# Will this change to a Trainium2 kernel pass its check?

The kernel runs 3 model parts in a row (beit, qwen317, starcoder3) on the 8 cores of one Trainium2 chip. It is written with Tile and Bass and kept as a source tree under src/, which a build step joins into one file. The check builds it, runs it in the instruction-level simulator with the race detector on, and compares the outputs with a reference. The source before the change passes.

## The change

~~~diff
--- a/src/beit/load.py
+++ b/src/beit/load.py
@@ -2,7 +2,7 @@
 from src.beit.config import ORDER, SLOT, TILES
 from src.common.consts import VECS, column
 from src.common.kit import ADD, MUL
-WQKV, BV, TOEP, WO, WUP, FILL, WDOWN, END = 2, 8, 9, 10, 12, 13, 17, 18
+WQKV, BV, TOEP, WO, WUP, FILL, WDOWN, END = 2, 8, 9, 10, 12, 13, 20, 22
 X = (0, 1, 5, 6, 7)
 SEMS = ("b_pre", "b_ga", "b_own")
 OWN = 7 * 16
@@ -27,7 +27,8 @@
     for dst, src in out:
         k.nc.sync.dma_start(out=dst, in_=src).then_inc(k.sem["b_own"], 16)
 def down_load(k):
-    return [(k.sb("b_wdown")[:], rows(k, "beit_w_down"), MIXED)]
+    down = rows(k, "beit_w_down")
+    return [(k.sb("b_wdown")[:, m : m + 2, :], down[:, m : m + 2, :], MIXED) for m in (0, 2)]
 def by_eight(w):
     return w.rearrange("(p j) c -> p j c", j=8)
 def gains(k, engine):
--- a/src/beit/mlp.py
+++ b/src/beit/mlp.py
@@ -33,7 +33,8 @@
     g = int(a >= EARLY)
     t = a - GROUPS[g][0]
     if a == 0:
-        stream.landed(k, nc, load.WDOWN)
+        for n in (0, 1):
+            stream.landed(k, nc, load.WDOWN + n)
         nc.wait_ge(s["o_d"], RESIDUAL + 2 * TILES)
     for n in halves:
         beit, qwen = (("d_ed", "x_ed"), ("d_ea", "x_ea"))[n]
--- a/src/common/mlp.py
+++ b/src/common/mlp.py
@@ -37,7 +37,8 @@
     def part(c, m0, m1):
         for m in range(m0, m1):
             if c == 0 and a == 0:
-                stream.landed(k, nc, M.down_load + m)
+                for p in range(M.down_loads):
+                    stream.landed(k, nc, M.down_load + M.down_loads * m + p)
             bank = FIRST_BANK if c == 0 else 4 + c % 4
             mm = nc.matmul(k.bank(bank), k.sb("m_hid")[:, a, m, :], columns(k.sb(M.down)[:, m, :], M, c), start=m == 0, stop=m == 5)
         if m1 == 6:
--- a/src/common/stream.py
+++ b/src/common/stream.py
@@ -1,16 +1,21 @@
 from src.common.sems import RING
 RUN = 1024
+DEPTH = 3
 def names():
     return [f"ring{n}" for n in range(RING)]
-def issue(k, loads, first, first_short=1 << 30):
+def issue(k, loads, first, beside=False):
     sp = k.nc.sync
     for n, (out, src, credit) in enumerate(loads, first):
-        if n >= RING:
-            sp.wait_ge(k.sem[f"ring{n % RING}"], 16 * (n // RING))
-        long = n >= first_short and len(src.shape) == 2 and src.shape[1] > RUN
+        before = n - (DEPTH if beside else RING)
+        if before >= 0:
+            landed(k, sp, before)
+        long = beside and len(src.shape) == 2 and src.shape[1] > RUN
         for name, count in credit or ():
             sp.wait_ge(k.sem[name], count)
         sp.dma_start(out=out, in_=src, max_dma_last_dim=RUN if long else None).then_inc(k.sem[f"ring{n % RING}"], 16)
 def landed(k, engine, n):
     engine.wait_ge(k.sem[f"ring{n % RING}"], 16 * (n // RING + 1))
+def all_landed(k, engine, n):
+    for m in range(n - RING + 1, n + 1):
+        landed(k, engine, m)
 
--- a/src/qwen/load.py
+++ b/src/qwen/load.py
@@ -2,25 +2,27 @@
 from src.common.kit import MUL
 WQ = FILL
 WKV = WQ + 1
-WO = BEIT_END + 1
-WDOWN = WO + 3
-GATE_UP = (WKV + 2, BEIT_END, WO + 1, WO + 2)
+UP = BEIT_END + 4
+WO = UP + 8
+WDOWN = WO + 2
 END = WDOWN + 6
 SEMS = ("q_small_in", "q_gain")
 def projection(k, name, lo, n, credits):
     return k.sb("q_wqkv")[:, :, lo : lo + n], rows(k, f"qwen317_w_{name}"), credits
-def gate_up(k, n, half, credits):
-    at = slice(half * 8, half * 8 + 8)
+def gate_up(k, n, pair, credits):
+    at = slice(pair * 2, pair * 2 + 2)
     return k.sb("q_wgu")[:, at, n, :], rows(k, f"qwen317_w_{('gate', 'up')[n]}")[:, at, :], credits
 def first_loads(k):
-    out = [projection(k, "q", 0, 256, None), projection(k, "k", 256, 128, None), projection(k, "v", 384, 128, None), gate_up(k, 0, 0, None)]
+    out = [projection(k, "q", 0, 256, None), projection(k, "k", 256, 128, None), projection(k, "v", 384, 128, None)]
+    out += [gate_up(k, 0, t, None) for t in range(4)]
     assert len(out) == BEIT_WDOWN - FILL
     return out
 def loads(k):
-    normed, handed, added, joined = (("h_in1", 16),), (("y_in1", 16), ("ss_in1", 16)), (("o_in0", 16),), (("h2_in0", 16),)
-    out = [gate_up(k, 0, 1, MIXED), (k.sb("q_wo")[:], rows(k, "qwen317_w_o"), normed), gate_up(k, 1, 0, handed), gate_up(k, 1, 1, handed)]
+    handed, added, joined = (("y_in0", 16),), (("o_in0", 16),), (("h2_in0", 16),)
+    out = [gate_up(k, 0, t, MIXED) for t in range(4, 8)] + [gate_up(k, 1, t, handed) for t in range(8)]
+    out += [(k.sb("q_wo")[:, g, :], rows(k, "qwen317_w_o")[:, g, :], handed) for g in range(2)]
     down = rows(k, "qwen317_w_down")
-    out += [(k.sb("q_wdown")[:, m, :], down[:, m, :], (handed, added, joined)[m // 2]) for m in range(6)]
+    out += [(k.sb("q_wdown")[:, m, :], down[:, m, :], added if m < 2 else joined) for m in range(6)]
     assert len(out) == END - BEIT_END
     return out
 def small_sp(k):
--- a/src/qwen/mlp.py
+++ b/src/qwen/mlp.py
@@ -6,13 +6,12 @@
 from src.qwen.config import FT
 class M:
     arrived, gathered, input, tiles, order = "h2_in", "q_h2_all", "q_hx", FT, 0
-    down, down_load, part, recv = "q_wdown", load.WDOWN, "q_part", "q_recv"
+    down, down_load, down_loads, part, recv = "q_wdown", load.WDOWN, 1, "q_part", "q_recv"
     unit, half, first, chunks, blocks, sent = 0, 0, 0, 4, None, 32
 def up_pe(k, u, at=None):
     nc, s, a, c = k.nc.tensor, k.sem, u // CHUNKS, u % CHUNKS
     if u == 0:
-        for n in load.GATE_UP:
-            stream.landed(k, nc, n)
+        stream.all_landed(k, nc, load.WO - 1)
         nc.wait_ge(s["root"], ROOT_QMLP + 1)
     if u >= 2:
         nc.wait_ge(s["m_h"], u - 1)
--- a/src/qwen/oproj.py
+++ b/src/qwen/oproj.py
@@ -9,7 +9,8 @@
 def pe(k, a, c0=0, c1=4):
     nc, s = k.nc.tensor, k.sem
     if a == 0 and c0 == 0:
-        stream.landed(k, nc, load.WO)
+        for n in (0, 1):
+            stream.landed(k, nc, load.WO + n)
     nc.wait_ge(s["q_me"], a + 1)
     if a:
         nc.wait_ge(s["x_ed"], 2)
--- a/src/sections/first.py
+++ b/src/sections/first.py
@@ -148,6 +148,6 @@
     stream.issue(k, q_load.first_loads(k), b_load.FILL)
     q_load.small_sp(k)
     consts.loads(k, k.nc.sync, 2)
-    stream.issue(k, b_load.down_load(k), b_load.WDOWN)
-    stream.issue(k, q_load.loads(k), b_load.END, b_load.END)
+    stream.issue(k, b_load.down_load(k), b_load.WDOWN, True)
+    stream.issue(k, q_load.loads(k), b_load.END, True)
 
--- a/src/sections/second.py
+++ b/src/sections/second.py
@@ -22,8 +22,8 @@
     s_mlp.up_pe(k, 0)
     s_norm.rows_pe(k, 0)
     s_mlp.up_pe(k, 1, {12: lambda: mlp.turn_pe(k, S, 0)})
-    s_mlp.up_pe(k, 2, {4: lambda: s_norm.sum_pe(k, 1), 12: lambda: mlp.turn_pe(k, S, 1), 20: lambda: s_norm.total_pe(k, 1)})
-    mlp.down_pe(k, S, 0)
+    s_mlp.up_pe(k, 2, {12: lambda: mlp.turn_pe(k, S, 1), 16: lambda: s_norm.sum_pe(k, 1)})
+    mlp.down_pe(k, S, 0, {0: lambda: s_norm.total_pe(k, 1)})
     s_norm.rows_pe(k, 1)
 def act(k):
     k.warm("Silu", 3)
@@ -101,7 +101,7 @@
     s_mlp.bias_pool(k, 1)
 def sp(k):
     sp = k.nc.sync
-    stream.issue(k, s_load.loads(k), s_load.WUP, s_load.WUP)
+    stream.issue(k, s_load.loads(k), s_load.WUP, True)
     for name, count in (("m_ed", 7), ("m_ea", 7), ("f_p", 6)):
         sp.wait_ge(k.sem[name], count)
     sp.nop().then_inc(k.sem["end2"], 1)
--- a/src/star/load.py
+++ b/src/star/load.py
@@ -2,24 +2,25 @@
 from src.common.mlp import CHUNKS
 from src.qwen.load import END as QWEN_END
 WUP = QWEN_END
-GROUP = 4
-BUP = WUP + 6
+GROUP, PARTS = 2, 3
+BUP = WUP + 12
 BDOWN = BUP + 1
 WDOWN = BDOWN + 1
-END = WDOWN + 2 * CHUNKS
+END = WDOWN + 2 * CHUNKS * PARTS
 def loads(k):
     out, up = [], rows(k, "starcoder3_w_up")
-    summed, normed, added = (("o_in1", 16), ("x_o", 8), ("p_sent", 32)), (("h2_in1", 16),), (("p_in0", 16),)
-    for n in range(6):
+    for n in range(12):
         at = slice(n * GROUP, (n + 1) * GROUP)
-        out.append((k.sb("s_wup")[:, at, :], up[:, at, :], (summed, summed, normed, normed, normed, added)[n]))
+        out.append((k.sb("s_wup")[:, at, :], up[:, at, :], (("o_in1", 16), ("x_o", 8), ("p_sent", 32))))
     out.append((k.sb("s_bup")[0:1, :], k.ins["starcoder3_b_up"][:].unsqueeze(0), (("m_o", 8),)))
     bias = k.ins["starcoder3_b_down"][:].rearrange("(j c) -> j c", j=8)
     out.append((k.sb("s_bd")[:], bias.unsqueeze(0).to_broadcast([16, 8, 384]), None))
     down = rows(k, "starcoder3_w_down")
-    windows = added, added, (("h3_in0", 16),), (("p_in1", 16),), (("m_u", 6),), None
+    windows = (("p_in0", 16),), (("h3_in0", 16),), (("m_u", 6),)
     for m in range(2 * CHUNKS):
-        out.append((k.sb("s_wdown")[:, m, :], down[:, m, :], windows[m]))
+        for n in range(PARTS):
+            at = slice(n * 1024, (n + 1) * 1024)
+            out.append((k.sb("s_wdown")[:, m, at], down[:, m, at], windows[m // 2]))
     assert len(out) == END - WUP
     return out
 
--- a/src/star/mlp.py
+++ b/src/star/mlp.py
@@ -14,7 +14,7 @@
     return min(n, 1), slice(lo * CHUNK_X, hi * CHUNK_X), BANK[n]
 class M:
     arrived, gathered, input, tiles, order = "h3_in", "s_h_all", "s_hx", FT, 8
-    down, down_load, part, recv = "s_wdown", load.WDOWN, "s_part", "s_recv"
+    down, down_load, down_loads, part, recv = "s_wdown", load.WDOWN, load.PARTS, "s_part", "s_recv"
     unit, half, first, chunks, blocks, sent = 6, 2, 8, 6, BLOCKS, 64
     before = 4
 def order_dve(k, a):
~~~

## Review

The diff moves star down weight credits, ring numbers and the place of s_norm.sum_pe and s_norm.total_pe in src/sections/second.py. Starting from the names in the diff: where are the tiles s_wup, s_wdown, s_bd, q_wgu, q_wo, q_wdown, b_wdown placed, and how many ring semaphores does RING give?

~~~text
$ grep -rnE 's_wup|s_wdown|s_bd\b|s_bup|q_wgu|q_wo\b|q_wdown|b_wdown|RING\b|MIXED' src
src/qwen/mlp.py:9:    down, down_load, part, recv = "q_wdown", load.WDOWN, "q_part", "q_recv"
src/qwen/mlp.py:23:        mm = nc.matmul(k.bank(u % 2), k.sb(f"q_hx{a}")[:, j, :], k.sb("q_wgu")[:, j, :, c * CHUNK : (c + 1) * CHUNK], start=j == 0, stop=j == FT - 1)
src/qwen/plan.py:6:    weights, end = stack(W2, ("q_wqkv", (128, 16, 512), BF), ("q_wo", (128, 2, 2048), BF), ("q_wgu", (128, 16, 2, 768), BF), ("q_wdown", (128, 6, 2048), BF))
src/qwen/load.py:1:from src.beit.load import END as BEIT_END, FILL, MIXED, WDOWN as BEIT_WDOWN, rows
src/qwen/load.py:14:    return k.sb("q_wgu")[:, at, n, :], rows(k, f"qwen317_w_{('gate', 'up')[n]}")[:, at, :], credits
src/qwen/load.py:21:    out = [gate_up(k, 0, 1, MIXED), (k.sb("q_wo")[:], rows(k, "qwen317_w_o"), normed), gate_up(k, 1, 0, handed), gate_up(k, 1, 1, handed)]
src/qwen/load.py:23:    out += [(k.sb("q_wdown")[:, m, :], down[:, m, :], (handed, added, joined)[m // 2]) for m in range(6)]
src/qwen/oproj.py:23:            mm = nc.matmul(k.bank(4 + c), k.sb("q_mixT")[:, a, g, :], k.sb("q_wo")[:, g, c * 512 : (c + 1) * 512], start=g == 0, stop=g == 1)
src/sections/third.py:5:USED = ("spread", "ident", "ones", "m_hid", "m_tok", "s_hx1", "s_bup", "s_wup", "s_wdown", "s_part", "s_recv", "s_res", *FIRST_USED)
src/common/stream.py:1:from src.common.sems import RING
src/common/stream.py:4:    return [f"ring{n}" for n in range(RING)]
src/common/stream.py:8:        if n >= RING:
src/common/stream.py:9:            sp.wait_ge(k.sem[f"ring{n % RING}"], 16 * (n // RING))
src/common/stream.py:13:        sp.dma_start(out=out, in_=src, max_dma_last_dim=RUN if long else None).then_inc(k.sem[f"ring{n % RING}"], 16)
src/common/stream.py:15:    engine.wait_ge(k.sem[f"ring{n % RING}"], 16 * (n // RING + 1))
src/common/sems.py:1:RING = 6
src/beit/mlp.py:47:            mm = nc.matmul(k.bank(PAIR[a] + n), k.sb(f"b_hidT{g}")[:, m, t * 128 : (t + 1) * 128], k.sb("b_wdown")[:, m, n * 512 : (n + 1) * 512], start=m == 0, stop=m == MT - 1)
src/beit/plan.py:6:                       ("b_wup", (128, 8, 512), BF), ("b_wdown", (128, 4, 1024), BF))
src/beit/load.py:9:MIXED = (("a_in", 80),)
src/beit/load.py:30:    return [(k.sb("b_wdown")[:], rows(k, "beit_w_down"), MIXED)]
src/star/mlp.py:17:    down, down_load, part, recv = "s_wdown", load.WDOWN, "s_part", "s_recv"
src/star/mlp.py:37:    nc.matmul(ps, k.sb("ones")[0:1, :], k.sb("s_bup")[0:1, c * CHUNK : (c + 1) * CHUNK], start=True, stop=False)
src/star/mlp.py:44:        mm = nc.matmul(ps, k.sb(f"s_hx{a}")[:, j, :], k.sb("s_wup")[:, j, c * CHUNK : (c + 1) * CHUNK], start=False, stop=j == FT - 1)
src/star/mlp.py:55:    nc.tensor_tensor(k.sb("s_res")[:, a, :], k.sb("s_xr")[:, a, :], k.sb("s_bd")[:], ADD).then_inc(s["z_b"], 1)
src/star/plan.py:6:    up, end = stack(W1, ("s_wup", (128, 24, 768), BF), ("s_bd", (128, 384), BF), ("s_res", (128, 2, 384), F32),
src/star/plan.py:9:    down, end = stack(W2, ("s_wdown", (128, 6, 3072), BF), ("s_y2", (128, 2, 384), BF))
src/star/plan.py:13:    small, end = stack(ACTS + 58_880, ("s_bup", (1, 768), BF), ("s_t", (128, 2, 256), F32))
src/star/load.py:15:        out.append((k.sb("s_wup")[:, at, :], up[:, at, :], (summed, summed, normed, normed, normed, added)[n]))
src/star/load.py:16:    out.append((k.sb("s_bup")[0:1, :], k.ins["starcoder3_b_up"][:].unsqueeze(0), (("m_o", 8),)))
src/star/load.py:18:    out.append((k.sb("s_bd")[:], bias.unsqueeze(0).to_broadcast([16, 8, 384]), None))
src/star/load.py:22:        out.append((k.sb("s_wdown")[:, m, :], down[:, m, :], windows[m]))
~~~

The grep showed s_wdown stacked from W2 (src/star/plan.py:9), s_wup and s_bd from W1 (line 6), and RING = 6. From src/star/mlp.py:44: which ring numbers does the star up projection wait for, and where do its hooks run?

~~~text
$ cat -n src/star/mlp.py | sed -n '1,62p'
1	from src.common import exchange, stream
2	from src.common.consts import column
3	from src.common.kit import ACT, ADD, MUL
4	from src.common.mlp import CHUNK, CHUNKS, ordered
5	from src.star import load
6	from src.star.config import FT, WRAP
7	SEMS = ("z_b", "z_p", "z_y")
8	REMOTE = ("y2_in0", "y2_in1", "y2_in2", "y2_in3")
9	BLOCKS, CHUNK_X = 8, 64
10	PIECES = ((0, 6), (0, 3), (3, 5), (5, 6))
11	BANK = (3, 3, 0, 1)
12	def piece(n):
13	    lo, hi = PIECES[n]
14	    return min(n, 1), slice(lo * CHUNK_X, hi * CHUNK_X), BANK[n]
15	class M:
16	    arrived, gathered, input, tiles, order = "h3_in", "s_h_all", "s_hx", FT, 8
17	    down, down_load, part, recv = "s_wdown", load.WDOWN, "s_part", "s_recv"
18	    unit, half, first, chunks, blocks, sent = 6, 2, 8, 6, BLOCKS, 64
19	    before = 4
20	def order_dve(k, a):
21	    nc, s = k.nc.vector, k.sem
22	    nc.wait_ge(s[f"{M.arrived}{a}"], exchange.LANDED)
23	    if a:
24	        nc.wait_ge(s["p_sent"], M.sent)
25	    for j in range(FT):
26	        out = k.sb(f"{M.input}{a}")[:, j, :].rearrange("p (r q) -> p r q", q=16)
27	        src = k.sb(f"{M.gathered}{a}")[:, :, j % WRAP * 16 : j % WRAP * 16 + 16]
28	        op = nc.tensor_scalar(out, src, column(k, "starcoder3_g_m", j), column(k, "starcoder3_b_m", j), MUL, ADD)
29	        if j % 4 == 3:
30	            op.then_inc(s["m_o"], 1)
31	def up_pe(k, u, at=None):
32	    nc, s, a, c, n = k.nc.tensor, k.sem, u // CHUNKS, u % CHUNKS, M.unit + u
33	    if u == 0:
34	        stream.landed(k, nc, load.BUP)
35	    nc.wait_ge(s["m_h"], n - 1)
36	    ps = k.bank(n % 2)[:, 0:CHUNK]
37	    nc.matmul(ps, k.sb("ones")[0:1, :], k.sb("s_bup")[0:1, c * CHUNK : (c + 1) * CHUNK], start=True, stop=False)
38	    for j in range(FT):
39	        ordered(k, M, a, j)
40	        if u == 0 and j % load.GROUP == 0:
41	            stream.landed(k, nc, load.WUP + j // load.GROUP)
42	        if at and j in at:
43	            at[j]()
44	        mm = nc.matmul(ps, k.sb(f"s_hx{a}")[:, j, :], k.sb("s_wup")[:, j, c * CHUNK : (c + 1) * CHUNK], start=False, stop=j == FT - 1)
45	    mm.then_inc(s["m_u"], 1)
46	def up_act(k, u):
47	    nc, s, n = k.nc.scalar, k.sem, M.unit + u
48	    nc.wait_ge(s["m_u"], n + 1)
49	    nc.wait_ge(s["m_t"], n - 1)
50	    nc.activation(k.sb("m_tok")[:, n % 2, :], k.bank(n % 2)[:, 0:CHUNK], ACT.Gelu_apprx_tanh).then_inc(s["m_h"], 1)
51	def bias_pool(k, a):
52	    nc, s = k.nc.gpsimd, k.sem
53	    stream.landed(k, nc, load.BDOWN)
54	    nc.wait_ge(s["f_rows"], 2 * a + 2)
55	    nc.tensor_tensor(k.sb("s_res")[:, a, :], k.sb("s_xr")[:, a, :], k.sb("s_bd")[:], ADD).then_inc(s["z_b"], 1)
56	def sum_pe(k, n):
57	    nc, s, (a, cols, bank), (lo, hi) = k.nc.tensor, k.sem, piece(n), PIECES[n]
58	    recv = k.sb("s_recv")[:, a, lo * 512 : hi * 512].rearrange("p (c j x) -> p j c x", j=BLOCKS, x=CHUNK_X)
59	    nc.wait_ge(s[f"p_in{2 + n}"], exchange.LANDED)
60	    if n < 2:
61	        nc.wait_ge(*((s["z_y"], 1) if n else (s["f_rows"], 4)))
62	    for j in range(BLOCKS):
~~~

Star up_pe waits BUP first, then WUP + j // GROUP (lines 34, 41), and runs hooks before matmul j (lines 42-44). s_wup rows formerly had three different credits and now have one. Which tiles share W1, W2 and ACTS, at which byte bases and sizes?

~~~text
$ grep -rnE 'stack\(|BF\)|F32\)|U8|^(W1|W2|ACTS)|W1 *=|W2 *=|ACTS *=|W1, W2|W1 \+|W2 \+|ACTS \+|\bend\b.*[-+]' src
src/qwen/plan.py:4:from src.common.layout import ACTS, TAIL, W1, W2
src/qwen/plan.py:6:    weights, end = stack(W2, ("q_wqkv", (128, 16, 512), BF), ("q_wo", (128, 2, 2048), BF), ("q_wgu", (128, 16, 2, 768), BF), ("q_wdown", (128, 6, 2048), BF))
src/qwen/plan.py:8:    early, end = stack(TAIL, ("q_ss", (16, 2), F32), ("q_ss_all", (128, 2), F32), ("q_cs", (128, 2, 2, 64), BF), ("q_gn", (128, 2, 128), BF))
src/qwen/plan.py:9:    attn, end = stack(W1, ("q_hT0", (128, 16, 128), BF), ("q_hT1", (128, 16, 128), BF), ("q_rope", (128, 2, 3, 2, 64), F32),
src/qwen/plan.py:10:                      ("q_qk", (128, 2, 3, 128), BF), ("q_qkT", (128, 2, 3, 128), BF), ("q_junk", (128, 3, 128), BF), ("q_v", (128, 2, 128), BF), ("q_p", (128, 2, 2, 256), BF),
src/qwen/plan.py:11:                      ("q_pT", (128, 2, 4, 128), BF), ("q_small", (128, 64), F32))
src/qwen/plan.py:12:    assert end <= W1 + 27_136
src/qwen/plan.py:13:    attn2, _ = stack(W1, ("q_opart", (128, 2, 2048), BF))
src/qwen/plan.py:14:    attn3, end = stack(ACTS + 45_568, ("b_hg", (128, 2, 256), BF), ("q_mixT", (128, 2, 2, 128), BF))
src/qwen/plan.py:15:    attn4, end = stack(ACTS + 49_152, ("q_tab", (128, 2, 2, 3, 2, 64), F32))
src/qwen/plan.py:16:    rows, _ = stack(W2 + 73_728, ("vec_rows2", (128, 128), BF), ("q_gnrow", (1, 256), BF))
src/qwen/plan.py:17:    wide = [row for name in ("q_h_all", "q_h2_all") for row in stack(ACTS, (f"{name}0", (128, 8, 256), BF))[0] + stack(ACTS + 33_792, (f"{name}1", (128, 8, 256), BF))[0]]
src/qwen/plan.py:18:    recv, _ = stack(ACTS + 4_096, ("q_recv_o", (128, 2, 2048), BF))
src/qwen/plan.py:19:    recv2, _ = stack(ACTS + 4_096, ("q_recv", (128, 2, 2048), BF))
src/qwen/plan.py:20:    inputs = stack(ACTS + 20_480, ("q_hx0", (128, 16, 128), BF))[0] + stack(ACTS + 26_624, ("q_hx1", (128, 16, 128), BF))[0]
src/qwen/plan.py:21:    tok, _ = stack(TAIL + 64, ("m_tok", (128, 2, 256), BF))
src/qwen/plan.py:22:    part, _ = stack(ACTS + 12_288, ("q_part", (128, 2, 2048), BF))
src/qwen/plan.py:23:    acts, end = stack(ACTS + 40_960, ("q_x1T", (128, 2, 256), F32), ("q_h2T", (128, 2, 256), BF), ("q_y1T", (128, 2, 384), BF), ("q_y1", (128, 2, 256), BF),
src/qwen/plan.py:24:                      *mlp.ROWS, ("r_sq", (128, 2, 256), F32), ("r_g", (128, 2, 256), F32), ("r_tok", (128, 2, 64), F32), ("r_rs", (128, 2, 16), F32),
src/qwen/plan.py:25:                      ("s_mom", (128, 2, 48), F32), ("s_h", (128, 2, 256), BF))
src/qwen/plan.py:26:    assert end <= ACTS + 58_880, end - ACTS
src/main.py:43:        rows, end = arena.stack(CONSTS, *consts.rows())
src/main.py:48:        k.y0_all = nc.dram_tensor("y0_all", [640, 1024], BF)
src/main.py:49:        k.y1_all = nc.dram_tensor("y1_all", [256, 2048], BF)
src/common/kit.py:20:        return self.bank(b, n).bitcast(BF)
src/common/arena.py:17:def stack(offset, *rows):
src/common/arena.py:24:    return nc.alloc_psum_tensor("psum_all", [128, 8 * 512], F32)
src/common/mlp.py:6:ROWS = [("m_hid", (128, 2, 6, 128), BF), ("m_silu", (128, 2, CHUNK), BF)]
src/common/consts.py:14:    return [("ident", (128, 128), BF), ("flip", (128, 128), BF), ("pick", (128, 16), BF), ("spread", (128, 136), BF), ("ident32", (128, 128), F32), ("ones", (128, 128), BF),
src/common/consts.py:15:            *((f"vecs{p}", (128, w), F32) for p, w in enumerate(WIDTH)),
src/common/consts.py:16:            ("mask", (128, 128), BF), ("warm", (128, 8), F32), ("ones32", (128, 1), F32), ("mean1", (128, 1), F32), ("mean2", (128, 1), F32), ("eps6", (128, 1), F32), ("eps5", (128, 1), F32)]
src/common/layout.py:2:W1 = 3_328
src/common/layout.py:3:W2 = W1 + 43_520
src/common/layout.py:4:ACTS = W2 + 98_304
src/common/layout.py:5:TAIL = ACTS + 66_176
src/beit/plan.py:5:    weights, _ = stack(W1, ("b_toep", (128, 2, 1152), BF), ("b_wqkv", (128, 3, 8, 128), BF), ("b_wo", (128, 8, 1024), BF),
src/beit/plan.py:6:                       ("b_wup", (128, 8, 512), BF), ("b_wdown", (128, 4, 1024), BF))
src/beit/plan.py:7:    folded, _ = stack(W1 + 35_328, ("b_wf", (128, 3, 8, 128), BF), ("b_bvb", (128, 128), F32), ("b_vrow", (1, 128), F32), ("b_one", (1, 128), F32),
src/beit/plan.py:8:                      ("b_kb", (128, 1), F32))
src/beit/plan.py:9:    weights2, _ = stack(ACTS + 40_960, ("b_p", (128, 3, 640), BF))
(73 lines in all)
~~~

Bases came out: W1 = 3328, W2 = W1 + 43520, ACTS = W2 + 98304. From W1, s_wup has 24*768*2 = 36864 bytes and so overlaps b_wup (27136 to 35328) and the head of b_wdown (35328 to 43520). Which other Beit tiles lie in the areas that the re-timed q_ and s_ loads overwrite?

~~~text
$ cat -n src/beit/plan.py | sed -n '1,40p'
1	from src.common.arena import stack
2	from src.common.kit import BF, F32
3	from src.common.layout import ACTS, TAIL, W1
4	def plan():
5	    weights, _ = stack(W1, ("b_toep", (128, 2, 1152), BF), ("b_wqkv", (128, 3, 8, 128), BF), ("b_wo", (128, 8, 1024), BF),
6	                       ("b_wup", (128, 8, 512), BF), ("b_wdown", (128, 4, 1024), BF))
7	    folded, _ = stack(W1 + 35_328, ("b_wf", (128, 3, 8, 128), BF), ("b_bvb", (128, 128), F32), ("b_vrow", (1, 128), F32), ("b_one", (1, 128), F32),
8	                      ("b_kb", (128, 1), F32))
9	    weights2, _ = stack(ACTS + 40_960, ("b_p", (128, 3, 640), BF))
10	    packs, _ = stack(ACTS + 55_296, ("vec_rows0", (128, 128), BF), ("vec_rows1", (128, 128), BF))
11	    first, _ = stack(ACTS, ("b_x", (128, 5, 1024), BF), ("b_hT", (128, 8, 640), BF))
12	    attn, end = stack(ACTS + 20_480, ("b_qT", (128, 2, 640), BF), ("b_kT", (128, 640), BF), ("b_v", (128, 5, 128), BF),
13	                      ("b_pT", (128, 2, 640), BF), ("b_mix", (128, 5, 128), BF), ("b_gb", (128, 2, 8), BF), ("b_g32", (128, 8), F32))
14	    assert end <= ACTS + 30_720
15	    ring, _ = stack(ACTS + 30_720, ("b_h", (128, 5, 1024), BF))
16	    mlp, end = stack(ACTS, ("b_h2T_all0", (128, 8, 8, 32), BF), ("b_h2T_all1", (128, 8, 8, 48), BF), ("b_recv", (128, 5, 1024), BF), ("b_part", (128, 5, 1024), BF),
17	                     ("b_hidT1", (128, 4, 384), BF), ("b_hidT0", (128, 4, 256), BF), ("b_h2", (80, 1024), BF), ("b_h2T0", (128, 8, 32), BF), ("b_h2T1", (128, 8, 48), BF),
18	                     ("b_ylate", (128, 3, 8, 16), F32))
19	    assert end <= ACTS + 40_960
20	    scaled = stack(ACTS + 55_296, ("b_h2s0", (128, 8, 32), F32))[0] + stack(ACTS + 56_832, ("b_h2s1", (128, 8, 48), F32))[0]
21	    keep, end = stack(ACTS + 40_960, ("b_x1", (80, 1024), F32), ("b_xb", (80, 1024), F32), ("b_bo", (80, 1024), BF),
22	                      ("b_lsa", (80, 1024), BF), ("b_mixo", (80, 1024), BF), ("b_mixT", (128, 8, 80), BF), ("b_bv", (1, 128), BF),
23	                      ("b_xown", (80, 1024), BF), ("b_bn", (128, 5, 2, 6), F32), ("b_mv", (128, 5, 2), F32), ("b_rs", (128, 5), F32),
24	                      ("b_nmax", (128, 10), F32), ("b_sum", (128, 10), F32), ("b_rec", (128, 10), F32), ("b_q8", (128, 1), F32),
25	                      ("b_bdl", (128, 8), F32), ("b_lsmT", (128, 8), F32), ("b_xbT", (128, 5, 8, 16), F32), ("b_y0T", (128, 5, 128), BF),
26	                      ("b_ytmp", (128, 2, 8, 16), F32), ("b_ysq", (128, 2, 128), BF), ("b_y0", (128, 5, 128), BF))
27	    assert end <= TAIL, end - ACTS
28	    return weights + weights2 + packs + folded + first + attn + ring + mlp + scaled + keep
~~~

The star plan was seen so far in three lines of the first grep: do other star tiles lie inside W1 or W2 next to s_bd, s_res and s_y2?

~~~text
$ cat -n src/star/plan.py | sed -n '1,30p'
1	from src.common.arena import stack
2	from src.common.kit import BF, F32
3	from src.common.layout import ACTS, W1, W2
4	from src.star import mlp
5	def plan():
6	    up, end = stack(W1, ("s_wup", (128, 24, 768), BF), ("s_bd", (128, 384), BF), ("s_res", (128, 2, 384), F32),
7	                    ("s_xa", (128, 256), BF), ("s_xb", (128, 384), BF), ("s_xr", (128, 2, 384), BF))
8	    assert end <= W2
9	    down, end = stack(W2, ("s_wdown", (128, 6, 3072), BF), ("s_y2", (128, 2, 384), BF))
10	    assert end <= W2 + 61_440
11	    recv, end = stack(W2 + 86_016, ("s_recv", (128, 2, 3072), BF))
12	    assert end == ACTS
13	    small, end = stack(ACTS + 58_880, ("s_bup", (1, 768), BF), ("s_t", (128, 2, 256), F32))
14	    assert end <= ACTS + 63_360
15	    outs, end = stack(W2 + 73_728, *((f"y2_sb{n}", (128, 8, (hi - lo) * mlp.CHUNK_X), BF) for n, (lo, hi) in enumerate(mlp.PIECES)))
16	    assert end <= W2 + 86_016
17	    part, end = stack(W2 + 61_440, ("s_part", (128, 2, 3072), BF))
18	    assert end == W2 + 73_728
19	    wide, _ = stack(ACTS + 20_480, ("s_h_all0", (128, 8, 256), BF), ("s_h_all1", (128, 8, 256), BF))
20	    inputs = stack(ACTS, ("s_hx0", (128, 24, 128), BF))[0] + stack(ACTS + 12_288, ("s_hx1", (128, 24, 128), BF))[0]
21	    return up + down + recv + small + outs + part + wide + inputs
~~~

Those plans answered the placement, not the order: b_toep, b_wqkv, b_wo, b_wup and the heads of b_wdown and b_wf are Beit tiles under s_wup; s_wdown 0 to 36864 of W2 lies over q_wqkv, q_wo and the head of q_wgu. Open hazards: early s_wup overwrite, partly landed tiles, ring counts with DEPTH 3, moved norm calls sharing a bank. From the hunk in src/common/mlp.py: how do down_pe, turn_pe and ordered wait, which banks do they use, and where would a hook 0 run?

~~~text
$ cat -n src/common/mlp.py | sed -n '1,75p'
1	from src.common import exchange, stream
2	from src.common.kit import ACT, BF
3	CHUNKS, CHUNK = 3, 256
4	SEMS = ("m_o", "m_u", "m_s", "m_h", "m_t", "m_e", "m_d", "m_ed", "m_ea", "p_sent")
5	REMOTE = ("p_in0", "p_in1", "p_in2", "p_in3", "p_in4", "p_in5")
6	ROWS = [("m_hid", (128, 2, 6, 128), BF), ("m_silu", (128, 2, CHUNK), BF)]
7	FIRST_BANK = 2
8	def order_dve(k, M, a):
9	    nc, s = k.nc.vector, k.sem
10	    nc.wait_ge(s[f"{M.arrived}{a}"], exchange.LANDED)
11	    if not a:
12	        nc.wait_ge(s["d_sent"], 5 * exchange.SENT)
13	    for g in range(M.tiles // 4):
14	        out = k.sb(f"{M.input}{a}")[:, 4 * g : 4 * g + 4, :].rearrange("p j (r q) -> p r j q", q=16)
15	        src = k.sb(f"{M.gathered}{a}")[:, :, 64 * g : 64 * g + 64].rearrange("p r (j q) -> p r j q", q=16)
16	        nc.tensor_copy(out, src).then_inc(s["m_o"], 1)
17	def ordered(k, M, a, j):
18	    if j % 4 == 0:
19	        k.nc.tensor.wait_ge(k.sem["m_o"], M.order + M.tiles // 4 * a + j // 4 + 1)
20	def turn_pe(k, M, u):
21	    nc, s, n, a = k.nc.tensor, k.sem, M.unit + u, u // CHUNKS
22	    nc.wait_ge(s["m_h"], n + 1)
23	    nc.wait_ge(s["m_e"], n)
24	    if u % CHUNKS == 0:
25	        nc.wait_ge(s["m_ed"], (M.first + M.chunks * a) // 2)
26	    for m in range(2):
27	        t = nc.transpose(k.bank_bf(4)[:, m * 128 : (m + 1) * 128], k.sb("m_tok")[:, n % 2, m * 128 : (m + 1) * 128], k.sb("ident")[:])
28	    t.then_inc(s["m_t"], 1)
29	def turn_dve(k, M, u):
30	    nc, s, n, a, c = k.nc.vector, k.sem, M.unit + u, u // CHUNKS, u % CHUNKS
31	    nc.wait_ge(s["m_t"], n + 1)
32	    if c == 0 and M.half:
33	        nc.wait_ge(s["m_d"], M.before * (a + 1))
34	    nc.tensor_copy(k.sb("m_hid")[:, a, 2 * c : 2 * c + 2, :], k.bank_bf(4)[:, 0:CHUNK].rearrange("p (m t) -> p m t", m=2)).then_inc(s["m_e"], 1)
35	def down_pe(k, M, a, after=None):
36	    nc, s, n = k.nc.tensor, k.sem, M.first + M.chunks * a
37	    def part(c, m0, m1):
38	        for m in range(m0, m1):
39	            if c == 0 and a == 0:
40	                stream.landed(k, nc, M.down_load + m)
41	            bank = FIRST_BANK if c == 0 else 4 + c % 4
42	            mm = nc.matmul(k.bank(bank), k.sb("m_hid")[:, a, m, :], columns(k.sb(M.down)[:, m, :], M, c), start=m == 0, stop=m == 5)
43	        if m1 == 6:
44	            mm.then_inc(s["m_d"], 1)
45	            if after and c in after:
46	                after[c]()
47	    if n:
48	        nc.wait_ge(s["m_ed"], n // 2)
49	        nc.wait_ge(s["m_ea"], n // 2)
50	    nc.wait_ge(s["m_e"], M.unit + CHUNKS * a + 2)
51	    for c in (0, 1):
52	        part(c, 0, 4)
53	    turn_pe(k, M, CHUNKS * a + 2)
54	    nc.wait_ge(s["m_e"], M.unit + CHUNKS * (a + 1))
55	    for c in (0, 1):
56	        part(c, 4, 6)
57	    for c in range(2, M.chunks):
58	        if c >= 4:
59	            nc.wait_ge(s["m_ea" if c % 2 else "m_ed"], (n + c - 4) // 2 + 1)
60	        part(c, 0, 6)
61	def columns(w, M, c):
62	    return w.rearrange("p (j c x) -> p c j x", j=M.blocks, x=512 // M.blocks)[:, c] if M.blocks else w[:, c * 512 : (c + 1) * 512]
63	def down_dve(k, M, a):
64	    empty(k, k.nc.vector, M, a, 0)
65	def down_act(k, M, a):
66	    empty(k, k.nc.scalar, M, a, 1)
67	def empty(k, engine, M, a, odd):
68	    s = k.sem
69	    if M.sent:
70	        engine.wait_ge(s["p_sent"], M.sent)
71	    for c in range(odd, M.chunks, 2):
72	        engine.wait_ge(s["m_d"], M.first + M.chunks * a + c + 1)
73	        out, ps = k.sb(M.part)[:, a, c * 512 : (c + 1) * 512], k.bank(4 + c % 4 if c else FIRST_BANK)
74	        if odd:
75	            engine.activation(out, ps, ACT.Copy).then_inc(s["m_ea"], 1)
~~~

The plans gave the tile placement, and the hunk in src/sections/second.py moves s_norm.sum_pe and s_norm.total_pe. What does total_pe wait for, which bank does it write, and what reads or reuses that bank?

~~~text
$ cat -n src/star/norm.py | sed -n '28,107p'
28	def order_dve(k, a):
29	    nc, s, y1 = k.nc.vector, k.sem, k.sb("q_y1T")[:, a, :]
30	    nc.tensor_copy(y1[:, 256:384], y1[:, 0:128]).then_inc(s["f_x"], 1)
31	    if a:
32	        nc.wait_ge(s["f_rows"], 2)
33	    nc.tensor_copy(k.sb("s_xa")[:].rearrange("p (t q j) -> p t j q", t=2, q=16), y1[:, 0:256].rearrange("p (j t q) -> p t j q", t=2, q=16))
34	    nc.wait_ge(s["f_x"], 2 * a + 1)
35	    nc.tensor_copy(k.sb("s_xb")[:].rearrange("p (t q j) -> p t j q", t=3, q=16), y1.rearrange("p (j t q) -> p t j q", t=3, q=16)).then_inc(s["f_x"], 1)
36	def rows_pe(k, a):
37	    nc, s, ps = k.nc.tensor, k.sem, k.bank_bf(3)
38	    nc.wait_ge(s["f_x"], 2 * a + 2)
39	    for n in range(5):
40	        src = k.sb("s_xa")[:, n * 128 : (n + 1) * 128] if n < 2 else k.sb("s_xb")[:, (n - 2) * 128 : (n - 1) * 128]
41	        t = nc.transpose(ps[:, n * 128 : (n + 1) * 128], src, k.sb("ident")[:])
42	    t.then_inc(s["f_p"], 1)
43	def total_pe(k, a):
44	    nc, s, tok = k.nc.tensor, k.sem, k.sb("r_tok")[:, a, :]
45	    nc.wait_ge(s["stat"], STAT_STAR + a + 1)
46	    nc.matmul(k.bank(3)[:, 256:288], k.sb("mean2")[:].to_broadcast([128, 128]), tok[:, 0:32], start=True, stop=False)
47	    nc.matmul(k.bank(3)[:, 256:288], k.sb("mean1")[:].to_broadcast([128, 128]), tok[:, 32:64], start=False, stop=True).then_inc(s["f_p"], 1)
48	def rows_act(k, a):
49	    nc, s = k.nc.scalar, k.sem
50	    nc.wait_ge(s["f_p"], 3 * a + 3)
51	    nc.activation(k.sb("q_y1")[:, a, :], k.bank_bf(3)[:, 0:ROWS], ACT.Copy).then_inc(s["f_rows"], 1)
52	    nc.activation(k.sb("s_xr")[:, a, :], k.bank_bf(3)[:, ROWS : ROWS + RES], ACT.Copy).then_inc(s["f_rows"], 1)
53	def rows_pool(k, a):
54	    k.nc.gpsimd.wait_ge(k.sem["f_rows"], 2 * a + 1)
55	    def place(rank):
56	        return k.y1_all[a * 128 + 16 * rank : a * 128 + 16 * rank + 16, :].rearrange("q (j c) -> (q j) c", j=8)
57	    exchange.to_first(k, [(place, k.sb("q_y1")[:, a, :])], "y1_in")
58	def moments_dve(k, a):
59	    nc, s, ps = k.nc.vector, k.sem, k.bank(3)
60	    mean, sq, var = (k.sb("s_mom")[:, a, n * 16 : (n + 1) * 16] for n in range(3))
61	    nc.wait_ge(s["f_p"], 3 * a + 2)
62	    nc.tensor_copy(mean, ps[:, 256:272]).then_inc(s["f_d"], 1)
63	    nc.wait_ge(s["f_d"], 7 * a + 2)
64	    nc.tensor_tensor(sq, mean, mean, MUL).then_inc(s["f_d"], 1)
65	    nc.wait_ge(s["f_d"], 7 * a + 3)
66	    nc.tensor_tensor(var, ps[:, 272:288], sq, SUB).then_inc(s["f_d"], 1)
67	    nc.wait_ge(s["f_d"], 7 * a + 4)
68	    nc.tensor_scalar(var, var, 0.0, 0.0, MAX, ADD).then_inc(s["f_d"], 1)
69	def root_act(k, a):
70	    nc, s = k.nc.scalar, k.sem
71	    nc.wait_ge(s["f_d"], 7 * a + 5)
72	    rows.inverse_root(k, k.sb("r_rs")[:, a, :], k.sb("s_mom")[:, a, 32:48], ROOT_STAR + a - 5, k.sb("eps5")[:])
73	def norm_dve(k, a):
74	    nc, s, rs, y1 = k.nc.vector, k.sem, k.sb("r_rs")[:, a, :], k.sb("q_y1T")[:, a, 0:256]
75	    t, h = k.sb("s_t")[:, a, :], k.sb("s_h")[:, a, :]
76	    nc.tensor_tensor(rows.tiles(t), rows.tiles(y1), rows.each_tile(k.sb("s_mom")[:, a, 0:16], WRAP), SUB).then_inc(s["f_d"], 1)
77	    nc.wait_ge(s["root"], ROOT_STAR + a + 1)
78	    nc.wait_ge(s["f_d"], 7 * a + 6)
79	    nc.tensor_tensor(rows.tiles(h), rows.tiles(t), rows.each_tile(rs, WRAP), MUL).then_inc(s["f_d"], 1)
80	def norm_pool(k, a):
81	    k.nc.gpsimd.wait_ge(k.sem["f_d"], 7 * a + 7)
82	    exchange.spread(k, k.sb(f"s_h_all{a}")[:], k.sb("s_h")[:, a, :], "R p c -> S p R c", f"h3_in{a}", "sent")
~~~

The plans gave no engine order, and the same hunk sits in src/sections/second.py. In which order do the engines run the qwen down projection, the star norm and the star up projection?

~~~text
$ cat -n src/sections/second.py | sed -n '1,80p'
1	from src.beit import tail as b_tail
2	from src.common import exchange, mlp, stream
3	from src.common.counts import TABLE
4	from src.qwen import mlp as q_mlp
5	from src.qwen import oproj as q_oproj
6	from src.star import load as s_load
7	from src.star import mlp as s_mlp
8	from src.star import norm as s_norm
9	Q, S = q_mlp.M, s_mlp.M
10	def pe(k):
11	    q_mlp.up_pe(k, 0)
12	    q_oproj.sum_pe(k, 1)
13	    b_tail.late_pe(k)
14	    q_mlp.up_pe(k, 1, {8: lambda: mlp.turn_pe(k, Q, 0), 12: lambda: q_oproj.square_pe(k, 1)})
15	    q_mlp.up_pe(k, 2, {4: lambda: b_tail.rows_pe(k), 8: lambda: mlp.turn_pe(k, Q, 1)})
16	    k.nc.tensor.wait_ge(k.sem["t_a"], 5)
17	    mlp.down_pe(k, Q, 0)
18	    q_mlp.up_pe(k, 3)
19	    q_mlp.up_pe(k, 4, {8: lambda: mlp.turn_pe(k, Q, 3)})
20	    q_mlp.up_pe(k, 5, {0: lambda: s_norm.sum_pe(k, 0), 8: lambda: mlp.turn_pe(k, Q, 4), 12: lambda: s_norm.total_pe(k, 0)})
21	    mlp.down_pe(k, Q, 1)
22	    s_mlp.up_pe(k, 0)
23	    s_norm.rows_pe(k, 0)
24	    s_mlp.up_pe(k, 1, {12: lambda: mlp.turn_pe(k, S, 0)})
25	    s_mlp.up_pe(k, 2, {4: lambda: s_norm.sum_pe(k, 1), 12: lambda: mlp.turn_pe(k, S, 1), 20: lambda: s_norm.total_pe(k, 1)})
26	    mlp.down_pe(k, S, 0)
27	    s_norm.rows_pe(k, 1)
28	def act(k):
29	    k.warm("Silu", 3)
30	    q_mlp.up_act(k, 0)
31	    k.table(TABLE)
32	    q_oproj.rows_act(k, 1)
33	    k.warm("Silu", 6)
34	    q_mlp.up_act(k, 1)
35	    b_tail.rows_act(k)
36	    q_mlp.up_act(k, 2)
37	    mlp.down_act(k, Q, 0)
38	    q_mlp.up_act(k, 3)
39	    q_mlp.up_act(k, 4)
40	    s_norm.out_act(k, 0)
41	    k.table(TABLE)
42	    s_norm.root_act(k, 0)
43	    k.warm("Silu", 7)
44	    q_mlp.up_act(k, 5)
45	    mlp.down_act(k, Q, 1)
46	    k.warm("Gelu_apprx_tanh", 4)
47	    s_mlp.up_act(k, 0)
48	    s_norm.rows_act(k, 0)
49	    s_mlp.up_act(k, 1)
50	    s_norm.out_act(k, 1)
51	    k.table(TABLE)
52	    s_norm.root_act(k, 1)
53	    k.warm("Gelu_apprx_tanh", 5)
54	    s_mlp.up_act(k, 2)
55	    mlp.down_act(k, S, 0)
56	    s_norm.rows_act(k, 1)
57	def dve(k):
58	    mlp.order_dve(k, Q, 0)
59	    q_mlp.up_dve(k, 0)
60	    q_oproj.rows_dve(k, 1)
61	    mlp.turn_dve(k, Q, 0)
62	    b_tail.late_dve(k)
63	    q_oproj.norm_dve(k, 1)
64	    for u in (1, 2):
65	        q_mlp.up_dve(k, u)
66	        mlp.turn_dve(k, Q, u)
67	    mlp.down_dve(k, Q, 0)
68	    mlp.order_dve(k, Q, 1)
69	    q_mlp.up_dve(k, 3)
70	    mlp.turn_dve(k, Q, 3)
71	    q_mlp.up_dve(k, 4)
72	    s_norm.out_dve(k, 0)
73	    mlp.turn_dve(k, Q, 4)
74	    s_norm.moments_dve(k, 0)
75	    s_norm.norm_dve(k, 0)
76	    q_mlp.up_dve(k, 5)
77	    mlp.turn_dve(k, Q, 5)
78	    mlp.down_dve(k, Q, 1)
79	    s_mlp.order_dve(k, 0)
80	    s_norm.order_dve(k, 0)
~~~

Hook 0 runs in part(0, 4, 6), behind turn_pe(2), which waits m_h 9. ACT runs root_act(1) before up_act(2); root_act(1) waits f_d 12 and moments_dve(1) waits f_p 5. Can any other line raise f_p, f_d or m_h, or call total_pe, root_act or moments_dve, and so break the cycle?

~~~text
$ grep -rnE '"f_p"|"f_d"|"m_h"|total_pe|root_act|moments_dve' src
src/qwen/mlp.py:18:        nc.wait_ge(s["m_h"], u - 1)
src/qwen/mlp.py:29:        nc.wait_ge(s["m_h"], u - 1)
src/qwen/mlp.py:36:    nc.tensor_tensor(k.sb("m_tok")[:, u % 2, :], k.bank(u % 2)[:, CHUNK : 2 * CHUNK], k.sb("m_silu")[:, u % 2, :], MUL).then_inc(s["m_h"], 1)
src/qwen/qkv.py:26:def root_act(k, a):
src/sections/first.py:73:    q_qkv.root_act(k, 0)
src/sections/first.py:75:    q_qkv.root_act(k, 1)
src/sections/second.py:20:    q_mlp.up_pe(k, 5, {0: lambda: s_norm.sum_pe(k, 0), 8: lambda: mlp.turn_pe(k, Q, 4), 12: lambda: s_norm.total_pe(k, 0)})
src/sections/second.py:25:    s_mlp.up_pe(k, 2, {4: lambda: s_norm.sum_pe(k, 1), 12: lambda: mlp.turn_pe(k, S, 1), 20: lambda: s_norm.total_pe(k, 1)})
src/sections/second.py:42:    s_norm.root_act(k, 0)
src/sections/second.py:52:    s_norm.root_act(k, 1)
src/sections/second.py:74:    s_norm.moments_dve(k, 0)
src/sections/second.py:84:    s_norm.moments_dve(k, 1)
src/sections/second.py:105:    for name, count in (("m_ed", 7), ("m_ea", 7), ("f_p", 6)):
src/common/mlp.py:4:SEMS = ("m_o", "m_u", "m_s", "m_h", "m_t", "m_e", "m_d", "m_ed", "m_ea", "p_sent")
src/common/mlp.py:22:    nc.wait_ge(s["m_h"], n + 1)
src/star/norm.py:5:SEMS = ("f_p", "f_d", "f_sq", "f_x", "f_rows")
src/star/norm.py:12:    rows.add_up(k, k.bank(3), k.sb("q_recv")[:, a, :], WRAP).then_inc(s["f_p"], 1)
src/star/norm.py:15:    nc.wait_ge(s["f_p"], 3 * a + 1)
src/star/norm.py:16:    nc.tensor_tensor(y1, k.bank(3)[:, 0:256], k.sb("q_x1T")[:, a, :], ADD).then_inc(s["f_d"], 1)
src/star/norm.py:17:    nc.wait_ge(s["f_d"], 7 * a + 1)
src/star/norm.py:25:    nc.wait_ge(s["f_d"], 7 * a + 1)
src/star/norm.py:42:    t.then_inc(s["f_p"], 1)
src/star/norm.py:43:def total_pe(k, a):
src/star/norm.py:47:    nc.matmul(k.bank(3)[:, 256:288], k.sb("mean1")[:].to_broadcast([128, 128]), tok[:, 32:64], start=False, stop=True).then_inc(s["f_p"], 1)
src/star/norm.py:50:    nc.wait_ge(s["f_p"], 3 * a + 3)
src/star/norm.py:58:def moments_dve(k, a):
src/star/norm.py:61:    nc.wait_ge(s["f_p"], 3 * a + 2)
src/star/norm.py:62:    nc.tensor_copy(mean, ps[:, 256:272]).then_inc(s["f_d"], 1)
src/star/norm.py:63:    nc.wait_ge(s["f_d"], 7 * a + 2)
src/star/norm.py:64:    nc.tensor_tensor(sq, mean, mean, MUL).then_inc(s["f_d"], 1)
src/star/norm.py:65:    nc.wait_ge(s["f_d"], 7 * a + 3)
src/star/norm.py:66:    nc.tensor_tensor(var, ps[:, 272:288], sq, SUB).then_inc(s["f_d"], 1)
src/star/norm.py:67:    nc.wait_ge(s["f_d"], 7 * a + 4)
src/star/norm.py:68:    nc.tensor_scalar(var, var, 0.0, 0.0, MAX, ADD).then_inc(s["f_d"], 1)
src/star/norm.py:69:def root_act(k, a):
src/star/norm.py:71:    nc.wait_ge(s["f_d"], 7 * a + 5)
src/star/norm.py:76:    nc.tensor_tensor(rows.tiles(t), rows.tiles(y1), rows.each_tile(k.sb("s_mom")[:, a, 0:16], WRAP), SUB).then_inc(s["f_d"], 1)
src/star/norm.py:78:    nc.wait_ge(s["f_d"], 7 * a + 6)
src/star/norm.py:79:    nc.tensor_tensor(rows.tiles(h), rows.tiles(t), rows.each_tile(rs, WRAP), MUL).then_inc(s["f_d"], 1)
src/star/norm.py:81:    k.nc.gpsimd.wait_ge(k.sem["f_d"], 7 * a + 7)
(42 lines in all)
~~~

The order of PE and ACT was shown, and src/star/norm.py from line 28 on. Which increments of f_p and f_d stand in the first lines of that file, in sum_pe and out_dve, so that f_p 5 and f_d 12 can be counted out?

~~~text
$ cat -n src/star/norm.py | sed -n '1,28p'
1	from src.common import exchange, rows
2	from src.common.counts import ROOT_STAR, STAT_STAR
3	from src.common.kit import ACT, ADD, FREE, MAX, MUL, SUB
4	from src.star.config import WRAP
5	SEMS = ("f_p", "f_d", "f_sq", "f_x", "f_rows")
6	REMOTE = ("h3_in0", "h3_in1", "y1_in")
7	ROWS, RES = 256, 384
8	def sum_pe(k, a):
9	    nc, s = k.nc.tensor, k.sem
10	    nc.wait_ge(s[f"p_in{a}"], exchange.LANDED)
11	    nc.wait_ge(*((s["f_rows"], 2) if a else (s["root"], ROOT_STAR)))
12	    rows.add_up(k, k.bank(3), k.sb("q_recv")[:, a, :], WRAP).then_inc(s["f_p"], 1)
13	def out_dve(k, a):
14	    nc, s, y1 = k.nc.vector, k.sem, k.sb("q_y1T")[:, a, 0:256]
15	    nc.wait_ge(s["f_p"], 3 * a + 1)
16	    nc.tensor_tensor(y1, k.bank(3)[:, 0:256], k.sb("q_x1T")[:, a, :], ADD).then_inc(s["f_d"], 1)
17	    nc.wait_ge(s["f_d"], 7 * a + 1)
18	    tok = k.sb("r_tok")[:, a, :].rearrange("p (h s q) -> p s h q", h=2, q=16)
19	    halves = y1.rearrange("p (h n q) -> p h q n", h=2, q=16)
20	    nc.tensor_reduce(tok[:, 0, :, :], halves, axis=FREE, op=ADD)
21	    nc.wait_ge(s["f_sq"], a + 1)
22	    nc.tensor_reduce(tok[:, 1, :, :], k.sb("r_sq")[:, a, :].rearrange("p (h q n) -> p h q n", h=2, q=16), axis=FREE, op=ADD).then_inc(s["stat"], 1)
23	def out_act(k, a):
24	    nc, s = k.nc.scalar, k.sem
25	    nc.wait_ge(s["f_d"], 7 * a + 1)
26	    out = k.sb("r_sq")[:, a, :].rearrange("p (h q n) -> p h n q", h=2, q=16)
27	    nc.activation(out, k.sb("q_y1T")[:, a, 0:256].rearrange("p (h n q) -> p h n q", h=2, q=16), ACT.Square).then_inc(s["f_sq"], 1)
28	def order_dve(k, a):
~~~

The order of DVE was shown up to src/sections/second.py:80 and its rest was cut. Where do moments_dve(1), turn_dve(S, 2) and the empty loops stand on DVE after that line, and what does SP wait for?

~~~text
$ cat -n src/sections/second.py | sed -n '80,110p'
80	    s_norm.order_dve(k, 0)
81	    mlp.turn_dve(k, S, 0)
82	    s_norm.out_dve(k, 1)
83	    mlp.turn_dve(k, S, 1)
84	    s_norm.moments_dve(k, 1)
85	    s_norm.norm_dve(k, 1)
86	    mlp.turn_dve(k, S, 2)
87	    mlp.down_dve(k, S, 0)
88	    s_norm.order_dve(k, 1)
89	    s_mlp.order_dve(k, 1)
90	def pool(k):
91	    q_oproj.norm_pool(k, 1)
92	    b_tail.rows_pool(k)
93	    mlp.down_pool(k, Q, 0)
94	    s_norm.norm_pool(k, 0)
95	    mlp.down_pool(k, Q, 1)
96	    s_norm.rows_pool(k, 0)
97	    s_mlp.bias_pool(k, 0)
98	    s_norm.norm_pool(k, 1)
99	    mlp.down_pool(k, S, 0)
100	    s_norm.rows_pool(k, 1)
101	    s_mlp.bias_pool(k, 1)
102	def sp(k):
103	    sp = k.nc.sync
104	    stream.issue(k, s_load.loads(k), s_load.WUP, s_load.WUP)
105	    for name, count in (("m_ed", 7), ("m_ea", 7), ("f_p", 6)):
106	        sp.wait_ge(k.sem[name], count)
107	    sp.nop().then_inc(k.sem["end2"], 1)
108	    exchange.first_waits(k, sp, {"y0_in": 5, "y1_in": 2})
109	    sp.nop().then_inc(k.sem["end2"], 1)
~~~

The first results answered no: f_p is raised only in src/star/norm.py (lines 12, 42, 47), and total_pe(1) has one call. The grep cut 2 of 42 lines; src/star/mlp.py:50 was read before. On DVE, moments_dve(1) stands ahead of turn_dve(S, 2). SP waits for f_p 6. Does the run end in the PE, ACT and DVE cycle?

## Verdict

1. The change re-cuts the weight loads and moves s_norm.total_pe(1) from hook 20 of star up_pe(2) to hook 0 of down_pe(S, 0).
2. Before, total_pe(1) ran ahead of the last matmul of up unit 2, so nothing on PE waited for that unit's activation first.
3. Now after[0] runs at src/common/mlp.py:43-46, in part(0, 4, 6) (line 56), behind turn_pe(2) (line 53). That waits m_h 6 + 2 + 1 = 9 (line 22): six qwen units and three star units. The ninth increment is star up_act(2) (src/star/mlp.py:50).
4. ACT has root_act(1) ahead of up_act(2) (src/sections/second.py:52-54). It waits f_d 7 + 5 = 12, whose increment is the last of moments_dve(1) (src/star/norm.py:68).
5. moments_dve(1) waits f_p 3 + 2 = 5 (line 61). The first four are sum_pe(0), total_pe(0), rows_pe(0) and sum_pe(1); the fifth is total_pe(1), which stands behind turn_pe(2). PE, ACT and DVE wait on each other: deadlock. This weighs most.
6. Still open: s_wup 0 to 36864 of W1 overlaps b_wup and b_wdown, now under o_in1, x_o 8 and p_sent 32; the ring waits when DEPTH 3 replaces six as the distance of the loads issued with beside; the changed q_wo and s_wdown credits. The lines that order the s_wup overwrite and the changed q_wo and s_wdown credits were not read. The cycle keeps the kernel from passing whatever they do.

Forecast: deadlock.

## The check

~~~text
tile_stack_beit_qwen317_starcoder3.py: 37 modules, 1798 lines
E   concourse.bass_interp.DeadlockException: Deadlock detected!
Core 1 deadlocked waiting for Sem202 (f_d), sem=8 is_ge 14 in I-3981
Core 1 deadlocked waiting for Sem198 (m_ed), sem=4 is_ge 7 in I-475
Core 1 deadlocked waiting for Sem201 (f_p), sem=4 is_ge 5 in I-2801
Core 1 deadlocked waiting for Sem202 (f_d), sem=8 is_ge 12 in I-2346
Core 1 deadlocked waiting for Sem194 (m_h), sem=8 is_ge 9 in I-2027
(cores stuck: [0, 1, 2, 3, 4, 5, 6, 7]; every core's waits and its program are in check.log)
1 failed
~~~

## Finding the cause

The run did end in that cycle: f_p stuck at 4 of 5, f_d at 8 of 12, m_h at 8 of 9. The ACT, DVE and PE lines read before match these three waits. Does the kernel pass with total_pe(1) back ahead of the last matmuls of star up unit 2, and the new loads and the later sum_pe(1) kept?

The message names three waits of one cycle: f_p 4 of 5, f_d 8 of 12 and m_h 8 of 9. f_p 5 is the wait of moments_dve(1) (src/star/norm.py:61), and its increment is that of total_pe(1). The change put that call in hook 0 of down_pe(S, 0), which runs after part(0, 4, 6) and so behind turn_pe(2) at src/common/mlp.py:54. turn_pe(2) waits m_h 9, raised by up_act(2). ACT comes to up_act(2) only past root_act(1) (src/sections/second.py:52-54), which waits f_d 12, and that is the last increment of moments_dve(1). The hunk in src/sections/second.py that took total_pe(1) out of up_pe(2) set it off.

~~~diff
--- a/src/sections/second.py
+++ b/src/sections/second.py
@@ -22,8 +22,8 @@
     s_mlp.up_pe(k, 0)
     s_norm.rows_pe(k, 0)
     s_mlp.up_pe(k, 1, {12: lambda: mlp.turn_pe(k, S, 0)})
-    s_mlp.up_pe(k, 2, {12: lambda: mlp.turn_pe(k, S, 1), 16: lambda: s_norm.sum_pe(k, 1)})
-    mlp.down_pe(k, S, 0, {0: lambda: s_norm.total_pe(k, 1)})
+    s_mlp.up_pe(k, 2, {12: lambda: mlp.turn_pe(k, S, 1), 16: lambda: s_norm.sum_pe(k, 1), 20: lambda: s_norm.total_pe(k, 1)})
+    mlp.down_pe(k, S, 0)
     s_norm.rows_pe(k, 1)
 def act(k):
     k.warm("Silu", 3)
~~~

The cycle goes: total_pe(1) raises f_p to 5 before PE waits for m_h 9, so moments_dve(1), root_act(1) and up_act(2) can run. The kernel likely passes. The open risks are the earlier s_wup overwrite, the ring counts at the step from six to three and the changed q_wo and s_wdown credits, which the stopped run may have hidden.

~~~text
tile_stack_beit_qwen317_starcoder3.py: 37 modules, 1798 lines
Relative error of output 0 in the simulator: 3.366e-03
Relative error of output 1 in the simulator: 4.792e-03
Relative error of output 2 in the simulator: 5.425e-03
1 passed
~~~

## Why

The change moved s_norm.total_pe(1) from hook 20 of star up_pe(2) to hook 0 of down_pe(S, 0) in src/sections/second.py. That hook runs behind turn_pe(2), which waits for m_h 9, raised by star up_act(2). On ACT, root_act(1) stands ahead of up_act(2) and waits for f_d 12, the last increment of moments_dve(1), which waits for f_p 5, raised by total_pe(1). The run deadlocked with f_p at 4, f_d at 8 and m_h at 8. With only total_pe(1) put back at hook 20, the new loads and sum_pe(1) at hook 16 kept, the check passed.

The kernel deadlocked with total_pe(1) behind the PE wait for up_act(2), which ACT reaches past root_act(1); with total_pe(1) ahead of that wait it passed, as did the source before the change.

Read before the verdict: src/star/mlp.py:1-62, src/beit/plan.py:1-40, src/star/plan.py:1-30, src/common/mlp.py:1-75, src/star/norm.py:28-107, src/sections/second.py:1-80, src/star/norm.py:1-28, src/sections/second.py:80-110.
